# Will this change to a Trainium2 kernel pass its check?

The kernel runs 3 model parts in a row (tinystar, lstm, stablelm) on the 8 cores of one Trainium2 chip. It is written with Tile and Bass and kept as a source tree under src/, which a build step joins into one file. The check builds it, runs it in the instruction-level simulator with the race detector on, and compares the outputs with a reference. The source before the change passes.

## The change

~~~diff
--- a/src/common/consts.py
+++ b/src/common/consts.py
@@ -1,6 +1,6 @@
 import concourse.bass as bass
 from src.common.order import Section
-from src.common.types import BF16, F32, P, Alu
+from src.common.types import BF16, F32, P, Act, Alu
 class Consts:
     def __init__(self, lanes, arena):
         nc = lanes.nc
@@ -13,6 +13,7 @@
         ident32 = scratch.take("ident32", [P, P], F32)
         count = scratch.take("count8", [P, 8], F32)
         self.pid = nc.partition_id()
+        self.spark = region.take("spark", [P, 1], F32)
         self.loaded = lanes.dma("consts")
         with Section(lanes, "consts") as s:
             n = s.pool.mark(nc.gpsimd.iota(count[:], [[1, 8]], base=0, channel_multiplier=0, allow_small_or_imprecise_dtypes=True))
@@ -20,10 +21,13 @@
             s.load(self.loaded, self.core[:], count[:, bass.ds(self.pid, 1)], self.core, count)
             n = s.pool.mark(nc.gpsimd.memset(ident32[:], 0.0))
             s.pool.wait(s.pool, n)
-            n = s.pool.mark(nc.gpsimd.affine_select(ident32[:], ident32[:], [[-1, P]], Alu.not_equal, 1.0, base=0, channel_multiplier=1))
+            made = s.pool.mark(nc.gpsimd.affine_select(ident32[:], ident32[:], [[-1, P]], Alu.not_equal, 1.0, base=0, channel_multiplier=1))
             s.dve.mark(nc.vector.memset(self.ones[:], 1.0))
-            s.dve.mark(nc.vector.memset(self.minus_half[:], -0.5))
-            s.dve.wait(s.pool, n)
+            n = s.dve.mark(nc.vector.memset(self.minus_half[:], -0.5))
+            s.act.wait(s.dve, n)
+            s.act.mark(nc.scalar.activation(self.spark[:], self.minus_half[:], Act.Exp))
+            s.done(s.act, self.spark, self.minus_half)
+            s.dve.wait(s.pool, made)
             s.dve.mark(nc.vector.tensor_copy(self.ident[:], ident32[:]))
             s.done(s.pool, count, ident32)
             s.done(s.dve, self.ident, self.ones, self.minus_half, ident32)
--- a/src/duet.py
+++ b/src/duet.py
@@ -37,16 +37,19 @@
     def spread(self, s):
         n = heads.rotate(s, self.sl)
         heads.spread(s, self.arena, self.c, self.sl, n)
+    def warm(self, n):
+        return lambda s: cell.warm(s, self.arena, self.c, self.ls, n)
     def pieces(self):
+        low, high = (0, 1), (2, 3)
         return (
-            (self.pump(1), self.second_drive, self.own_inputs(0), self.turn(3), self.by_step(2), self.by_step(3)),
-            (self.pump(1), self.own_inputs(1), self.drive(1, range(4)), self.turn(3)),
-            (self.pump(1), self.project(0), self.first_rows, self.turn(4), self.by_step(4)),
-            (self.pump(1), self.by_step(5), self.own_inputs(2), self.drive(2, range(4)), self.statistics, self.turn(3)),
-            (self.pump(1), self.turned, self.by_step(6), self.turn(4)),
-            (self.pump(1), self.by_step(7), self.own_inputs(3), self.drive(3, range(4)), self.qkv(0), self.turn(2)),
-            (self.pump(1), self.qkv(1), self.project(1), self.turn(4)),
-            (self.pump(1), self.spread, self.project(2), self.turn(5)),
+            (self.pump(1), self.second_drive, self.own_inputs(0), self.by_step(2), self.by_step(3), self.drive(1, low), self.turn(2), self.warm(4)),
+            (self.pump(1), self.own_inputs(1), self.drive(1, high), self.turn(4), self.warm(6)),
+            (self.pump(1), self.project(0), self.first_rows, self.by_step(4), self.turn(4), self.warm(6)),
+            (self.pump(1), self.by_step(5), self.own_inputs(2), self.drive(2, low), self.drive(2, high), self.statistics, self.turn(3), self.warm(4)),
+            (self.pump(1), self.turned, self.by_step(6), self.turn(4), self.warm(6)),
+            (self.pump(1), self.by_step(7), self.own_inputs(3), self.drive(3, low), self.drive(3, high), self.qkv(0), self.warm(4)),
+            (self.pump(1), self.qkv(1), self.project(1), self.turn(4), self.warm(4)),
+            (self.pump(1), self.spread, self.project(2), self.turn(4), self.warm(6)),
         )
     def run(self, x, send_outputs):
         lanes, arena, c, ls, sl = self.lanes, self.arena, self.c, self.ls, self.sl
@@ -85,7 +88,8 @@
                     d.take(g)
                 d.finish(half)
         for half in range(2):
-            self.exchange.gather(sl.mixall[:, :, :, half * 64:half * 64 + 64], sl.mixt[half][:], "R p u b -> S p R u b")
-        output.run(lanes, arena, sl)
+            self.exchange.gather(sl.mixall[half][:].rearrange("p r u b -> p r (u b)"), sl.mixt[half][:].rearrange("p u b -> p (u b)"))
+        for half in range(2):
+            output.run(lanes, arena, sl, half)
         self.exchange.gather(sl.y2all[:], sl.y2[:])
 
--- a/src/lstm/cell.py
+++ b/src/lstm/cell.py
@@ -31,6 +31,11 @@
                 first = s.pe.mark(last)
     s.done(s.pe, p.w_back, arena.pairs[i % 2], at=s.pe.mark(last))
     return first, s.pe.n
+def warm(s, arena, c, p, n):
+    s.claim(s.pe, 7)
+    for _ in range(n):
+        last = s.lanes.nc.tensor.matmul(arena.bank(7), lhsT=c.ident[:], rhs=p.w_back[:, 0, :], start=True, stop=True)
+    s.done(s.pe, p.w_back, c.ident, arena.pairs[3], at=s.pe.mark(last))
 def advance(s, arena, p, i, t, ready):
     nc, gates = s.lanes.nc, gates_of(arena, i)
     view = gates.rearrange("p (q n) -> p q n", n=PITCH)[:, :, t * SEQS:(t + 1) * SEQS]
--- a/src/schedule.py
+++ b/src/schedule.py
@@ -24,18 +24,19 @@
     slots = ts.slots.tensors
     w_back, w_in, h0a, h0b, c0, *rest = lstm_load.loads(ins, c, ls)
     start = [w_v.over(slots[6]), w_in.over(slots[0]), w_back.over(slots[1]), h0a.over(slots[0]), h0b.over(slots[1]), c0.over(slots[6]), *rest]
-    return [*first, *second[:3], *second[3:9], w_q, w_k, *keys[:2], *second[9:], *keys[2:5], *start, *keys[5:], *values, w_o]
+    wkv, w_q1, w_o1 = second[:3]
+    return [*first, *keys[:2], wkv, w_q1, w_o1, *second[3:9], w_q, w_k, *keys[2:4], *second[9:], *keys[4:7], *start, keys[7], *values, w_o]
 def run(tc, ins, outs):
     nc = tc.nc
     arena, lanes = Arena(nc), Lanes(tc)
     ts, ls, sl = TinystarPlan(arena), LstmPlan(arena), StablelmPlan(arena)
-    y0all = nc.dram_tensor("y0all", [P, 8, D], BF16)
-    y1all = nc.dram_tensor("y1all", [SEQS, 8, STEPS * P], BF16)
+    y0all = nc.dram_tensor("y0all", [P, 8, D], BF16, addr_space="Shared")
+    y1all = nc.dram_tensor("y1all", [SEQS, 8, STEPS * P], BF16, addr_space="Shared")
     c = Consts(lanes, arena)
     stream = Stream(lanes)
     stream.add(all_loads(ins, c, ts, ls, sl))
     keys = Keys(lanes, arena, c, sl)
-    buffers = [*(t[:] for t in (*ts.kvall, *ls.xt, *ls.state, sl.x, sl.mixall, sl.y2all)), y0all[:, :, :], y1all[:, :, :]]
+    buffers = [*(t[:] for t in (*ts.kvall, *ls.xt, *ls.state, sl.x, *sl.mixall, sl.y2all)), y0all[:, :, :], y1all[:, :, :]]
     vectors = lanes.dma("sl_vectors")
     with Exchange(tc, SENDS, buffers) as exchange:
         def between():
--- a/src/stablelm/attend.py
+++ b/src/stablelm/attend.py
@@ -17,7 +17,7 @@
             keys = p.keys[b // CHUNK]
             for pair in range(2):
                 at = (2 * (b % PER) + pair) * 8
-                last = nc.tensor.matmul(ps[:, at:at + 8], lhsT=keys[:, b % CHUNK, pair * P:(pair + 1) * P], rhs=p.qx[:, b, :],
+                last = nc.tensor.matmul(ps[:, at:at + 8], lhsT=keys[:, b % CHUNK, pair * P:(pair + 1) * P], rhs=p.qx[:, :, b],
                                         start=at == 0, stop=at == 504, skip_group_check=True)
         self.scored[g] = s.pe.mark(last)
         s.done(s.pe, p.qx, self.arena.pairs[g // 2], *p.keys[2 * g:2 * g + 2])
@@ -60,7 +60,7 @@
         s.dve.mark(nc.vector.transpose(p.back[:, g, :], p.weights[:, g, :]))
         s.dve.wait_self()
         src = p.back[:, g, :].rearrange("p (r s b) -> p r s b", r=2, s=2)
-        out = p.px[g][:].rearrange("p b r (h s) -> p h r s b", s=2)
+        out = p.px[g][:].rearrange("p r (h s) b -> p h r s b", s=2)
         for h, (lane, do) in enumerate(((s.act, nc.scalar.copy), (s.dve, nc.vector.tensor_copy)) * 2):
             rows = slice(h * PER, (h + 1) * PER)
             lane.wait(s.dve, s.dve.n if lane is s.act and h == 0 else 0)
@@ -78,7 +78,7 @@
             values, at = p.values[b // CHUNK], b % PER * 8
             s.arrived(s.pe, values)
             for pair in range(2):
-                last = nc.tensor.matmul(ps[:, at:at + 8], lhsT=values[:, b % CHUNK, pair * P:(pair + 1) * P], rhs=p.px[g][:, b % PER, pair, :],
+                last = nc.tensor.matmul(ps[:, at:at + 8], lhsT=values[:, b % CHUNK, pair * P:(pair + 1) * P], rhs=p.px[g][:, pair, :, b % PER],
                                         start=at == 0 and pair == 0, stop=b % PER == PER - 1 and pair == 1, skip_group_check=True)
         self.mixed[g] = s.pe.mark(last)
         s.done(s.pe, p.px[g], self.arena.pairs[2 + g // 2], *p.values[2 * g:2 * g + 2])
--- a/src/stablelm/heads.py
+++ b/src/stablelm/heads.py
@@ -84,7 +84,7 @@
         lane.wait(s.pe, k)
         lane.wait(s.dve, n)
         src = ps[:, 0:2 * P].rearrange("p (h b) -> p h b", b=BATCH)
-        out = p.qx[:].rearrange("p b (h s) -> p s h b", s=2)
+        out = p.qx[:].rearrange("p (h s) b -> p s h b", s=2)
         for t in range(2):
             rows = slice(t * E, (t + 1) * E)
             lane.mark(do(out[rows, t, 2 * u:2 * u + 2], src[rows]))
--- a/src/stablelm/output.py
+++ b/src/stablelm/output.py
@@ -1,15 +1,16 @@
 from src.common.order import Section
 from src.common.types import P, Alu
 from src.stablelm.config import KT, OWN
-def run(lanes, arena, p):
+def run(lanes, arena, p, half):
     nc = lanes.nc
-    with Section(lanes, "output") as s:
-        ps = arena.bank(4)[:, 0:OWN]
+    rows = slice(half * 64, half * 64 + 64)
+    with Section(lanes, f"output{half}") as s:
+        ps = arena.bank(4 + half)[rows, 0:OWN]
         for k in range(KT):
-            last = nc.tensor.matmul(ps, lhsT=p.mixall[:, k // 2, k % 2, :], rhs=p.w_o[:, k, :], start=k == 0, stop=k == KT - 1)
+            last = nc.tensor.matmul(ps, lhsT=p.mixall[half][:, k // 2, k % 2, :], rhs=p.w_o[:, k, :], start=k == 0, stop=k == KT - 1)
         n = s.pe.mark(last)
         s.dve.wait(s.pe, n)
-        s.dve.mark(nc.vector.tensor_tensor(p.y2[:], p.xown[:], ps, Alu.add))
-        s.done(s.pe, p.w_o, p.mixall, arena.pairs[2])
+        s.dve.mark(nc.vector.tensor_tensor(p.y2[rows, :], p.xown[rows, :], ps, Alu.add))
+        s.done(s.pe, p.w_o, p.mixall[half], arena.pairs[2])
         s.done(s.dve, p.y2, p.xown, arena.pairs[2])
 
--- a/src/stablelm/plan.py
+++ b/src/stablelm/plan.py
@@ -31,14 +31,14 @@
         self.qkv = early.take("sl_qkv", [P, 3 * OWN], F32)
         self.rot = early.take("sl_rot", [P, 2, 8 * 2 * ROT], F32)
         self.qd = early.take("sl_qd", [P, HEADS, P], BF16)
-        self.qx = early.take("sl_qx", [P, BATCH, 8], BF16)
+        self.qx = early.take("sl_qx", [P, 8, BATCH], BF16)
         self.xn = arena.region("act", skip=43904).take("sl_xn", [P, HALF], BF16)
         late = arena.region("act", skip=12 * KB)
         self.quarters = late.take("sl_quarters", [P, GROUPS, P], F32)
         self.turned = late.take("sl_turned", [P, GROUPS, P], F32)
         self.back = late.take("sl_back", [P, GROUPS, P], BF16)
         self.weights = late.take("sl_weights", [P, GROUPS, P], BF16)
-        self.px = [late.take(f"sl_px{g}", [P, PER, 2, 8], BF16) for g in range(GROUPS)]
+        self.px = [late.take(f"sl_px{g}", [P, 2, 8, PER], BF16) for g in range(GROUPS)]
         self.y2all = late.take("sl_y2all", [P, 8, OWN], BF16)
         self.ht = arena.region("act", skip=26112).take("sl_ht", [P, KT, P], BF16)
         late = arena.region("act", skip=26112)
@@ -48,5 +48,5 @@
         self.mixt = [late.take(f"sl_mixt{i}", [P, 2, P // 2], BF16) for i in range(2)]
         self.y2 = late.take("sl_y2", [P, OWN], BF16)
         self.conv = late.take("sl_conv", [P, 2, P], F32)
-        self.mixall = late.take("sl_mixall", [P, 8, 2, P], BF16)
+        self.mixall = [late.take(f"sl_mixall{i}", [P, 8, 2, P // 2], BF16) for i in range(2)]
 
--- a/src/tinystar/layers.py
+++ b/src/tinystar/layers.py
@@ -14,5 +14,5 @@
             between()
         else:
             before_last()
-        ffn.run(lanes, arena, c, p, l, stream, ((1, 4), (1, 16))[l])
+        ffn.run(lanes, arena, c, p, l, stream, ((1, 6), (1, 14))[l])
 
--- a/src/tinystar/start.py
+++ b/src/tinystar/start.py
@@ -32,6 +32,7 @@
     nc = lanes.nc
     gap = arena.region("act", skip=36 * 1024).take("gap", [P, 2 * P], F32)
     gaps(nc, gap)
+    rows_beyond(nc, p)
     tokens, vectors = lanes.dma("tokens"), [lanes.dma(f"vectors{l}") for l in range(LAYERS)]
     with Section(lanes, "start") as s:
         load.first(s, ins, c, p, tokens)
@@ -48,7 +49,6 @@
         s.done(s.dve, arena.pairs[2])
     return gap, vectors
 def later(lanes, arena, c, p, ins, gap, vectors):
-    rows_beyond(lanes.nc, p)
     with Section(lanes, "masks") as s:
         masks(s, arena, c, p, gap)
         load.vectors(s, ins, p, 1, vectors[1])
~~~

## Review

The change touches the constants, the duet pieces, the load order and the attention layouts. How does a Section turn claim, done, wait and mark into real ordering?

~~~text
$ cat -n src/common/order.py | sed -n '1,61p'
1	class Lane:
2	    def __init__(self, engine, sem):
3	        self.engine, self.sem, self.n, self.seen = engine, sem, 0, {}
4	    def mark(self, inst, by=1):
5	        inst.then_inc(self.sem, by)
6	        self.n += by
7	        return self.n
8	    def wait(self, other, n):
9	        if n > self.seen.get(other, 0):
10	            self.engine.wait_ge(other.sem, n)
11	            self.seen[other] = n
12	    def wait_self(self):
13	        self.wait(self, self.n)
14	class Lanes:
15	    def __init__(self, tc):
16	        nc = tc.nc
17	        self.tc, self.nc = tc, nc
18	        self.pe = Lane(nc.tensor, tc.alloc_semaphore("lane_pe"))
19	        self.act = Lane(nc.scalar, tc.alloc_semaphore("lane_act"))
20	        self.dve = Lane(nc.vector, tc.alloc_semaphore("lane_dve"))
21	        self.pool = Lane(nc.gpsimd, tc.alloc_semaphore("lane_pool"))
22	        self.sp = Lane(nc.sync, None)
23	        self.dmas = []
24	    def dma(self, name):
25	        lane = Lane(None, self.tc.alloc_semaphore(name))
26	        self.dmas.append(lane)
27	        return lane
28	class Section:
29	    def __init__(self, lanes, name):
30	        self.lanes, self.name, self.keys, self.credits, self.arrivals = lanes, name, {}, {}, {}
31	        self.pe, self.act, self.dve, self.pool, self.sp = lanes.pe, lanes.act, lanes.dve, lanes.pool, lanes.sp
32	    def _all(self):
33	        return [self.pe, self.act, self.dve, self.pool, self.sp, *self.lanes.dmas]
34	    def __enter__(self):
35	        for lane in self._all():
36	            lane.n, lane.seen = 0, {}
37	        self.guard = self.lanes.tc.tile_critical(name=self.name, done=self.keys)
38	        self.guard.__enter__()
39	        return self
40	    def done(self, lane, *tensors, at=None):
41	        self.keys.setdefault((lane.sem, lane.n if at is None else at), []).extend(t[:] for t in tensors)
42	    def give(self, what, lane, n=None):
43	        self.credits.setdefault(what, []).append((lane, lane.n if n is None else n))
44	    def claim(self, lane, *what):
45	        for one in what:
46	            for other, n in self.credits.pop(one, ()):
47	                lane.wait(other, n)
48	    def arrived(self, lane, tensor):
49	        for dma, n in self.arrivals.get(tensor.name, ()):
50	            lane.wait(dma, n)
51	    def load(self, lane, out, in_, *tensors, engine=None):
52	        n = lane.mark((engine or self.lanes.nc.sync).dma_start(out=out, in_=in_), 16)
53	        if tensors:
54	            self.done(lane, *tensors)
55	        return n
56	    def __exit__(self, *args):
57	        if args[0] is None:
58	            for lane in self._all():
59	                if lane.n:
60	                    self.keys.setdefault((lane.sem, lane.n), [])
61	        return self.guard.__exit__(*args)
~~~

The change rewrites the pieces of src/duet.py. In which order do the pieces, the turns and the attention run there?

~~~text
$ cat -n src/duet.py | sed -n '1,80p'
1	from src.common import norm
2	from src.common.order import Section
3	from src.lstm import cell, project, start, steps
4	from src.stablelm import attend, heads, load, output
5	class Duet:
6	    def __init__(self, lanes, arena, c, ls, sl, keys, stream, exchange):
7	        self.lanes, self.arena, self.c, self.ls, self.sl, self.stream, self.exchange = lanes, arena, c, ls, sl, stream, exchange
8	        self.keys = keys
9	        self.own = [lanes.dma(f"own{i}") for i in range(5)]
10	    def turn(self, n):
11	        return lambda s: self.keys.turn(s, n)
12	    def pump(self, n):
13	        return lambda s: self.stream.pump(s, n)
14	    def drive(self, i, quarters, step=(0, 1)):
15	        return lambda s: cell.drive(s, self.arena, self.c, self.ls, i, quarters, step)
16	    def second_drive(self, s):
17	        s.pe.wait(s.dve, 2)
18	        self.drive(0, range(4), (1,))(s)
19	    def by_step(self, n):
20	        return lambda s: s.give(("inputs", n // 2), s.dve, cell.by_step(s, s.dve, self.ls, n // 2, n % 2))
21	    def own_inputs(self, i):
22	        def piece(s):
23	            s.sp.wait(s.dve, s.dve.n)
24	            project.own_columns(s, self.c, self.ls, i, self.own[i])
25	        return piece
26	    def project(self, i):
27	        return lambda s: project.pair(s, self.arena, self.c, self.ls, i, 7)
28	    def first_rows(self, s):
29	        project.first_rows(s, self.arena, self.c, self.ls, 6)
30	    def statistics(self, s):
31	        heads.statistics(s, self.sl)
32	        load.own_input(s, self.c, self.sl, self.own[4])
33	    def turned(self, s):
34	        heads.turned(s, self.arena, self.c, self.sl)
35	    def qkv(self, part):
36	        return lambda s: heads.project(s, self.arena, self.c, self.sl, part)
37	    def spread(self, s):
38	        n = heads.rotate(s, self.sl)
39	        heads.spread(s, self.arena, self.c, self.sl, n)
40	    def pieces(self):
41	        return (
42	            (self.pump(1), self.second_drive, self.own_inputs(0), self.turn(3), self.by_step(2), self.by_step(3)),
43	            (self.pump(1), self.own_inputs(1), self.drive(1, range(4)), self.turn(3)),
44	            (self.pump(1), self.project(0), self.first_rows, self.turn(4), self.by_step(4)),
45	            (self.pump(1), self.by_step(5), self.own_inputs(2), self.drive(2, range(4)), self.statistics, self.turn(3)),
46	            (self.pump(1), self.turned, self.by_step(6), self.turn(4)),
47	            (self.pump(1), self.by_step(7), self.own_inputs(3), self.drive(3, range(4)), self.qkv(0), self.turn(2)),
48	            (self.pump(1), self.qkv(1), self.project(1), self.turn(4)),
49	            (self.pump(1), self.spread, self.project(2), self.turn(5)),
50	        )
51	    def run(self, x, send_outputs):
52	        lanes, arena, c, ls, sl = self.lanes, self.arena, self.c, self.ls, self.sl
53	        start.turned(lanes, arena, c, ls, x, self.exchange)
54	        start.start_state(lanes, arena, c, ls)
55	        with Section(lanes, "wait") as s:
56	            self.keys.turn(s, 4)
57	        for n, pieces in enumerate(self.pieces()):
58	            steps.run(lanes, arena, c, ls, n, self.exchange, pieces)
59	            if n == 2:
60	                self.exchange.gather(sl.x[:], ls.first[:])
61	            if n == 3:
62	                norm.power(lanes, c, sl)
63	        with Section(lanes, "last_rows") as s:
64	            self.stream.pump(s, len(self.stream.loads) - self.stream.sent)
65	            self.keys.turn(s, 32 - self.keys.next)
66	            self.project(3)(s)
67	        send_outputs()
68	        with Section(lanes, "decode") as s:
69	            d = attend.Decode(s, arena, c, sl)
70	            d.prepare()
71	            for g in range(4):
72	                d.scores(g)
73	            for g in range(4):
74	                d.rows(g)
75	                d.top(g)
76	                if g:
77	                    d.spread(g - 1)
78	                d.weigh(g)
79	            d.spread(3)
80	            for half in range(2):
~~~

order.py lines 44 to 47 show that claim pops the credits and waits only for the lanes that gave them. The hazards named are warm on bank 7 over a live bank, and the key order. What do cell.drive, by_step and advance touch?

~~~text
$ cat -n src/lstm/cell.py | sed -n '1,54p'
1	from src.common.types import P, Act, Alu
2	from src.lstm.config import CELL, FORGET, FT, IN, KT, OUT, PER, PITCH, SEQS
3	def gates_of(arena, i):
4	    return arena.bank(2 * (i % 2), 2)
5	def by_step(s, lane, p, i, t):
6	    src = p.xt[2 * i + t]
7	    view = src[:].rearrange("p r (f b) -> p f b r", f=FT)
8	    do = {s.dve: s.lanes.nc.vector.tensor_copy, s.act: s.lanes.nc.scalar.copy, s.pool: s.lanes.nc.gpsimd.tensor_copy}[lane]
9	    n = lane.mark(do(p.xs[i][:, t].rearrange("p f (b r) -> p f b r", r=8), view))
10	    s.done(lane, p.xs[i], src)
11	    return n
12	def drive(s, arena, c, p, i, quarters, steps=(0, 1)):
13	    nc, gates = s.lanes.nc, gates_of(arena, i)
14	    s.claim(s.pe, ("inputs", i), ("gates", i % 2))
15	    for q in quarters:
16	        out = gates[:, q * PITCH + steps[0] * SEQS:q * PITCH + (steps[-1] + 1) * SEQS]
17	        for k in range(KT):
18	            nc.tensor.matmul(out, lhsT=p.w_in[:, k, q * P:(q + 1) * P], rhs=p.xs[i][:, steps[0]:steps[-1] + 1, k % FT, :], start=i > 0 and q % 2 == 0 and k == 0, stop=False,
19	                             skip_group_check=True)
20	        last = nc.tensor.matmul(out, lhsT=p.b_in[:, q * P:(q + 1) * P], rhs=c.ones[:, 0:len(steps) * SEQS], start=False, stop=False,
21	                                skip_group_check=True)
22	    s.done(s.pe, p.w_in, p.b_in, p.xs[i], c.ones, arena.pairs[i % 2], at=s.pe.mark(last))
23	def back(s, arena, p, i, t, state):
24	    nc, gates = s.lanes.nc, gates_of(arena, i)
25	    for q in (IN, FORGET, OUT, CELL):
26	        at = q * PITCH + t * SEQS
27	        for k in range(KT):
28	            last = nc.tensor.matmul(gates[:, at:at + SEQS], lhsT=p.w_back[:, k, q * P:(q + 1) * P], rhs=state[:, k, :], start=i + t == 0 and q % 2 == 0 and k == 0,
29	                                    stop=k == KT - 1, skip_group_check=True)
30	            if q == IN and k == 0:
31	                first = s.pe.mark(last)
32	    s.done(s.pe, p.w_back, arena.pairs[i % 2], at=s.pe.mark(last))
33	    return first, s.pe.n
34	def advance(s, arena, p, i, t, ready):
35	    nc, gates = s.lanes.nc, gates_of(arena, i)
36	    view = gates.rearrange("p (q n) -> p q n", n=PITCH)[:, :, t * SEQS:(t + 1) * SEQS]
37	    old, new = p.cell[t], p.cell[1 - t]
38	    s.act.wait(s.pe, ready)
39	    sig = s.act.mark(nc.scalar.activation(p.gate[:, 0:3, :], view[:, 0:3, :], Act.Sigmoid))
40	    tan = s.act.mark(nc.scalar.activation(p.gate[:, CELL, :], view[:, CELL, :], Act.Tanh))
41	    s.give(("gates", i % 2), s.act, tan)
42	    s.dve.wait(s.act, sig)
43	    s.dve.mark(nc.vector.tensor_tensor(p.prod[:, 1, :], p.gate[:, FORGET, :], old[:], Alu.mult))
44	    s.dve.wait(s.act, tan)
45	    s.dve.mark(nc.vector.tensor_tensor(p.prod[:, 0, :], p.gate[:, IN, :], p.gate[:, CELL, :], Alu.mult))
46	    s.dve.wait_self()
47	    n = s.dve.mark(nc.vector.tensor_tensor(new[:], p.prod[:, 0, :], p.prod[:, 1, :], Alu.add))
48	    s.act.wait(s.dve, n)
49	    n = s.act.mark(nc.scalar.activation(p.prod[:, 0, :], new[:], Act.Tanh))
50	    s.dve.wait(s.act, n)
51	    s.done(s.act, p.prod, new)
52	    s.dve.mark(nc.vector.tensor_tensor(p.send[t][:], p.gate[:, OUT, :], p.prod[:, 0, :], Alu.mult))
53	    s.done(s.dve, p.gate, p.prod, p.send[t], *p.cell)
54	    s.done(s.act, p.gate, arena.pairs[i % 2])
~~~

cell.py lines 14 to 22 show that drive claims inputs and gates of i and starts a bank only at even q, so the low and high split keeps both start flags; lines 34 to 54 give the cell update. How does steps.run place the pieces around back and advance, and what is already counted on DVE there?

~~~text
$ cat -n src/lstm/steps.py | sed -n '1,26p'
1	from src.common.order import Section
2	from src.lstm import cell
3	from src.lstm.config import EARLY, STEPS
4	from src.lstm.start import send_inputs
5	def run(lanes, arena, c, p, n, exchange, pieces):
6	    i, t = divmod(n, 2)
7	    with Section(lanes, f"step{n}") as s:
8	        if n == 0:
9	            state = p.h0t
10	            first, ready = cell.back(s, arena, p, 0, 0, state)
11	            for k in range(2):
12	                cell.by_step(s, s.dve, p, 0, k)
13	            s.pe.wait(s.dve, 1)
14	            cell.drive(s, arena, c, p, 0, range(4), (0,))
15	            first = ready = s.pe.n
16	        else:
17	            state = p.state[(n - 1) // 2]
18	            first, ready = cell.back(s, arena, p, i, t, state[:, (n - 1) % 2])
19	        s.done(s.pe, state)
20	        cell.advance(s, arena, p, i, t, ready)
21	        s.sp.wait(s.pe, first)
22	        for piece in pieces:
23	            piece(s)
24	    exchange.gather(p.state[i][:, t], p.send[t][:])
25	    if EARLY + n < STEPS:
26	        send_inputs(p, exchange, EARLY + n)
~~~

steps.py lines 7 to 23 show a step's Section, with two by_step marks of steps.py on DVE only at n equal to 0 and every piece after advance. How does the stream queue, order, send and credit its loads, and what does a load wait for when it lands over an older tensor?

~~~text
$ cat -n src/common/stream.py | sed -n '1,42p'
1	RING = 10
2	class Load:
3	    def __init__(self, tensor, *copies):
4	        self.tensor, self.copies, self.names = tensor, copies, [tensor.name]
5	    def over(self, *tensors):
6	        self.names += [t.name for t in tensors]
7	        return self
8	class Slots:
9	    def __init__(self, tensors):
10	        self.tensors, self.put, self.got = tensors, 0, 0
11	    def free(self, s, *tensors):
12	        s.done(s.pe, *tensors)
13	        for t in tensors:
14	            s.give(t.name, s.pe)
15	    def load(self, view):
16	        self.put += 1
17	        t = self.tensors[(self.put - 1) % len(self.tensors)]
18	        return Load(t, (t[:], view))
19	    def halves(self, low, high):
20	        load = self.load(low)
21	        half = load.tensor.shape[0] // 2
22	        return Load(load.tensor, (load.tensor[0:half], low), (load.tensor[half:], high))
23	    def take(self):
24	        self.got += 1
25	        return self.tensors[(self.got - 1) % len(self.tensors)]
26	class Stream:
27	    def __init__(self, lanes):
28	        self.lanes = lanes
29	        self.rings = [lanes.dma(f"ring{i}") for i in range(RING)]
30	        self.loads, self.sent = [], 0
31	    def add(self, loads):
32	        self.loads += loads
33	    def pump(self, s, n=1):
34	        for load in self.loads[self.sent:self.sent + n]:
35	            lane = self.rings[self.sent % RING]
36	            s.sp.wait(lane, lane.n)
37	            s.claim(s.sp, *load.names)
38	            for out, in_ in load.copies:
39	                s.load(lane, out, in_)
40	            s.done(lane, load.tensor)
41	            s.arrivals.setdefault(load.tensor.name, []).append((lane, lane.n))
42	            self.sent += 1
~~~

src/schedule.py builds the list of loads and its lines are changed. Which slots do the named loads take over, and where are the key loads sent relative to the other loads?

~~~text
$ cat -n src/schedule.py | sed -n '1,56p'
1	from src.common.arena import Arena
2	from src.common.consts import Consts
3	from src.common.exchange import Exchange
4	from src.common.order import Lanes, Section
5	from src.common.stream import Stream
6	from src.common.types import BF16, P
7	from src.duet import Duet
8	from src.lstm import load as lstm_load
9	from src.lstm.config import SEQS, STEPS
10	from src.lstm.plan import Plan as LstmPlan
11	from src.stablelm import load as stablelm_load
12	from src.stablelm.keys import Keys
13	from src.stablelm.plan import Plan as StablelmPlan
14	from src.tinystar import layers as tinystar
15	from src.tinystar import load as tinystar_load
16	from src.tinystar.config import D
17	from src.tinystar.plan import Plan as TinystarPlan
18	SENDS = 2 + STEPS + STEPS + 1 + 2 + 2 + 1
19	def all_loads(ins, c, ts, ls, sl):
20	    first, second = tinystar_load.loads(ins, ts, 0), tinystar_load.loads(ins, ts, 1)
21	    keys = stablelm_load.cache(sl.keys, ins["stablelm_k_past"])
22	    values = stablelm_load.cache(sl.values, ins["stablelm_v_past"], 2)
23	    w_q, w_k, w_v, w_o = stablelm_load.weights(ins, sl)
24	    slots = ts.slots.tensors
25	    w_back, w_in, h0a, h0b, c0, *rest = lstm_load.loads(ins, c, ls)
26	    start = [w_v.over(slots[6]), w_in.over(slots[0]), w_back.over(slots[1]), h0a.over(slots[0]), h0b.over(slots[1]), c0.over(slots[6]), *rest]
27	    return [*first, *second[:3], *second[3:9], w_q, w_k, *keys[:2], *second[9:], *keys[2:5], *start, *keys[5:], *values, w_o]
28	def run(tc, ins, outs):
29	    nc = tc.nc
30	    arena, lanes = Arena(nc), Lanes(tc)
31	    ts, ls, sl = TinystarPlan(arena), LstmPlan(arena), StablelmPlan(arena)
32	    y0all = nc.dram_tensor("y0all", [P, 8, D], BF16)
33	    y1all = nc.dram_tensor("y1all", [SEQS, 8, STEPS * P], BF16)
34	    c = Consts(lanes, arena)
35	    stream = Stream(lanes)
36	    stream.add(all_loads(ins, c, ts, ls, sl))
37	    keys = Keys(lanes, arena, c, sl)
38	    buffers = [*(t[:] for t in (*ts.kvall, *ls.xt, *ls.state, sl.x, sl.mixall, sl.y2all)), y0all[:, :, :], y1all[:, :, :]]
39	    vectors = lanes.dma("sl_vectors")
40	    with Exchange(tc, SENDS, buffers) as exchange:
41	        def between():
42	            with Section(lanes, "sl_small") as s:
43	                stablelm_load.small(s, ins, sl, vectors)
44	        def before_last():
45	            with Section(lanes, "sl_columns") as s:
46	                stablelm_load.columns(s, arena, c, sl, 4)
47	        tinystar.run(lanes, arena, c, ts, stream, exchange, ins, between, before_last)
48	        def send_outputs():
49	            exchange.gather(y0all[:, :, :], ls.y0[:])
50	            exchange.gather(y1all[:, :, :], ls.y1[:].rearrange("b s u -> b (s u)"))
51	            nc.sync.dma_start(out=outs[0].rearrange("(i c) d -> i c d", c=8), in_=y0all[:, :, :])
52	            for n in range(STEPS):
53	                rows = outs[1][n * SEQS:(n + 1) * SEQS, :].rearrange("b (r u) -> b r u", u=P)
54	                nc.sync.dma_start(out=rows, in_=y1all[:, :, n * P:(n + 1) * P])
55	        Duet(lanes, arena, c, ls, sl, keys, stream, exchange).run(ts.x, send_outputs)
56	    nc.sync.dma_start(out=outs[2][:, :], in_=sl.y2all[:].rearrange("b r n -> b (r n)"))
~~~

stream.py lines 33 to 42 show that pump sends the next loads by count, with SP waiting for the count of the load's own ring (line 36) and for credits of the same Section (line 37); schedule.py line 27 holds the old order and the change moves two key loads ahead of the second layer. Where is pump called and by how many, so that each load can be placed in its Section?

~~~text
$ grep -rnE 'pump|\.take\(\)|\.free\(|\.halves\(|slots\.load|stream' src
src/duet.py:6:    def __init__(self, lanes, arena, c, ls, sl, keys, stream, exchange):
src/duet.py:7:        self.lanes, self.arena, self.c, self.ls, self.sl, self.stream, self.exchange = lanes, arena, c, ls, sl, stream, exchange
src/duet.py:12:    def pump(self, n):
src/duet.py:13:        return lambda s: self.stream.pump(s, n)
src/duet.py:42:            (self.pump(1), self.second_drive, self.own_inputs(0), self.turn(3), self.by_step(2), self.by_step(3)),
src/duet.py:43:            (self.pump(1), self.own_inputs(1), self.drive(1, range(4)), self.turn(3)),
src/duet.py:44:            (self.pump(1), self.project(0), self.first_rows, self.turn(4), self.by_step(4)),
src/duet.py:45:            (self.pump(1), self.by_step(5), self.own_inputs(2), self.drive(2, range(4)), self.statistics, self.turn(3)),
src/duet.py:46:            (self.pump(1), self.turned, self.by_step(6), self.turn(4)),
src/duet.py:47:            (self.pump(1), self.by_step(7), self.own_inputs(3), self.drive(3, range(4)), self.qkv(0), self.turn(2)),
src/duet.py:48:            (self.pump(1), self.qkv(1), self.project(1), self.turn(4)),
src/duet.py:49:            (self.pump(1), self.spread, self.project(2), self.turn(5)),
src/duet.py:64:            self.stream.pump(s, len(self.stream.loads) - self.stream.sent)
src/tinystar/layers.py:3:def run(lanes, arena, c, p, stream, exchange, ins, between, before_last):
src/tinystar/layers.py:4:    gap, vectors = start.run(lanes, arena, c, p, stream, ins)
src/tinystar/layers.py:10:        attend.run(lanes, arena, c, p, l, stream, (7, 10)[l])
src/tinystar/layers.py:17:        ffn.run(lanes, arena, c, p, l, stream, ((1, 4), (1, 16))[l])
src/tinystar/start.py:31:def run(lanes, arena, c, p, stream, ins):
src/tinystar/start.py:38:        stream.pump(s, 2)
src/tinystar/project.py:46:    p.slots.free(s, w)
src/tinystar/project.py:57:        queries(s, arena, p, l, p.slots.take(), tiles)
src/tinystar/plan.py:1:from src.common.stream import Slots
src/tinystar/ffn.py:35:                p.slots.free(s, weights[t // 6])
src/tinystar/ffn.py:43:def run(lanes, arena, c, p, l, stream, loads):
src/tinystar/ffn.py:46:        w_o = p.slots.take()
src/tinystar/ffn.py:48:        p.slots.free(s, w_o)
src/tinystar/ffn.py:49:        stream.pump(s, loads[0])
src/tinystar/ffn.py:57:        ups = [p.slots.take() for _ in range(4)]
src/tinystar/ffn.py:61:        stream.pump(s, loads[1])
src/tinystar/ffn.py:62:        downs = [p.slots.take() for _ in range(4)]
src/tinystar/ffn.py:64:        p.slots.free(s, *downs)
src/tinystar/attend.py:135:def run(lanes, arena, c, p, l, stream, loads):
src/tinystar/attend.py:140:        stream.pump(s, loads)
src/tinystar/load.py:2:from src.common.stream import Load
src/tinystar/load.py:42:    loads = [p.slots.load(view("tinystar_w_q")), p.slots.halves(w_o[0], w_o[1])]
src/tinystar/load.py:43:    return loads + [p.slots.load(up[:, :, b * D:(b + 1) * D]) for b in range(4)] + [p.slots.load(down[b]) for b in range(4)]
src/schedule.py:5:from src.common.stream import Stream
src/schedule.py:35:    stream = Stream(lanes)
src/schedule.py:36:    stream.add(all_loads(ins, c, ts, ls, sl))
src/schedule.py:47:        tinystar.run(lanes, arena, c, ts, stream, exchange, ins, between, before_last)
(44 lines in all)
~~~

The pumps before step 0 are 2 in start.py line 38, 7 and 10 in layers.py line 10, then the two ffn counts, of which the change makes 1, 6 and 1, 14. What is the exact list of loads of one layer, and which of them does the slot ring place?

~~~text
$ cat -n src/tinystar/load.py | sed -n '1,45p'
1	import concourse.bass as bass
2	from src.common.stream import Load
3	from src.common.types import P, Alu
4	from src.tinystar.config import B_A, B_KV, B_M, B_Q, B_UP, D, E, G_A, G_M, HEADS, KT, SCALE
5	def first(s, ins, c, p, lane):
6	    view = ins["tinystar_x"].rearrange("(i c) d -> i c d", c=8)[:, bass.ds(c.pid, 1), :]
7	    return s.load(lane, p.xn[:], view.rearrange("i c d -> i (c d)"), p.xn)
8	def key_value_weights(ins, p, l):
9	    view = lambda name: ins[name][l, :, :].rearrange("(p k) n -> p k n", k=KT)
10	    return Load(p.wkv[l], (p.wkv[l][:, :, 0:E], view("tinystar_w_k")), (p.wkv[l][:, :, E:P], view("tinystar_w_v")))
11	def vectors(s, ins, p, l, lane):
12	    load = lambda out, in_: s.load(lane, out, in_, engine=None if l else s.lanes.nc.scalar)
13	    for at, name in ((G_A, "g_a"), (B_A, "b_a"), (G_M, "g_m"), (B_M, "b_m")):
14	        load(p.vec16[l][:, at:at + KT], ins["tinystar_" + name][l, :].rearrange("(p k) -> p k", k=KT))
15	    load(p.vec16[l][:, B_UP:B_Q].rearrange("p (b k) -> p b k", k=KT), ins["tinystar_b_up"][l, :].rearrange("(b p k) -> p b k", p=P, k=KT))
16	    heads = ins["tinystar_b_q"][l, :].rearrange("(h e) -> h e", e=E)
17	    for h, name in enumerate(("b_k", "b_v")):
18	        cols = slice(h * E, (h + 1) * E)
19	        load(p.vrows[l][0:HEADS, cols], heads)
20	        load(p.vrows[l][HEADS:HEADS + 1, cols], ins["tinystar_" + name][l:l + 1, :])
21	    for h, name in enumerate(("b_o", "b_down")):
22	        load(p.rows[l][0:1, h * D:(h + 1) * D], ins["tinystar_" + name][l:l + 1, :])
23	    s.done(lane, p.vrows[l], p.rows[l], p.vec16[l])
24	def vector_columns(s, arena, c, p, l, bank, lane):
25	    nc = s.lanes.nc
26	    n = HEADS + 1
27	    ps = arena.bank16(bank)[:, 0:n]
28	    s.pe.wait(lane, lane.n)
29	    k = s.pe.mark(nc.tensor.transpose(ps, p.vrows[l][:], c.ident[0:n, 0:n]))
30	    s.done(s.pe, p.vrows[l])
31	    s.dve.wait(lane, lane.n)
32	    s.dve.mark(nc.vector.tensor_copy(p.vec[l][:, 0:B_Q], p.vec16[l][:]))
33	    s.dve.wait(s.pe, k)
34	    s.dve.mark(nc.vector.tensor_scalar(p.vec[l][:, B_Q:B_KV], ps[:, 0:HEADS], SCALE, None, Alu.mult))
35	    s.dve.mark(nc.vector.tensor_copy(p.vec[l][:, B_KV:B_KV + 1], ps[:, HEADS:n]))
36	    s.done(s.dve, p.vec[l], p.vec16[l])
37	def blocks(ins, p, l):
38	    view = lambda name: ins[name][l, :, :].rearrange("(p k) n -> p k n", k=KT)
39	    up = view("tinystar_w_up")
40	    down = ins["tinystar_w_down"][l, :, :].rearrange("(b p k) n -> b p k n", p=P, k=KT)
41	    w_o = ins["tinystar_w_o"][l, :, :].rearrange("(u k e) n -> u e k n", u=2, e=E)
42	    loads = [p.slots.load(view("tinystar_w_q")), p.slots.halves(w_o[0], w_o[1])]
43	    return loads + [p.slots.load(up[:, :, b * D:(b + 1) * D]) for b in range(4)] + [p.slots.load(down[b]) for b in range(4)]
44	def loads(ins, p, l):
45	    return [key_value_weights(ins, p, l), *blocks(ins, p, l)]
~~~

The slot counts work out: load.py lines 42 to 45 make 11 loads per layer, so ffn.py line 61 with 6 sends the last down block, keys 0 and 1 and the three second loads, and attend 10 and 1 follow. Open now is bank 7 under warm: which banks do project, rotate and spread use, and are they given back?

~~~text
$ cat -n src/stablelm/heads.py | sed -n '18,96p'
18	            i = k % 4
19	            norm.scale(s, lane, p.ht[:, k, :], ps[:, i * P:(i + 1) * P], p.vec[:, k:k + 1], p.vec[:, KT + k:KT + k + 1])
20	        s.give(6 + h, lane)
21	        s.done(lane, p.ht, p.vec, arena.pairs[3])
22	    s.done(s.pe, p.xn, c.ident, arena.pairs[3])
23	def project(s, arena, c, p, part):
24	    nc = s.lanes.nc
25	    s.claim(s.pe, 6 + part)
26	    for n in ((0, 1), (2,))[part]:
27	        ps = arena.bank(6 + part)[:, n % 2 * OWN:(n % 2 + 1) * OWN]
28	        for k in range(KT):
29	            nc.tensor.matmul(ps, lhsT=p.ht[:, k, :], rhs=p.w[n][:, k, :], start=n != 1 and k == 0, stop=False, skip_group_check=True)
30	        bias = p.bias[:, n * OWN:(n + 1) * OWN]
31	        last = nc.tensor.matmul(ps, lhsT=c.ones[:, 0:P], rhs=bias, start=False, stop=True, skip_group_check=True)
32	        s.done(s.pe, p.w[n], at=s.pe.mark(last))
33	    lane, do = (s.dve, nc.vector.tensor_copy) if part else (s.act, nc.scalar.copy)
34	    lane.wait(s.pe, s.pe.n)
35	    cols = slice(0, 2 * OWN) if part == 0 else slice(2 * OWN, 3 * OWN)
36	    s.give(6 + part, lane, lane.mark(do(p.qkv[:, cols], arena.bank(6 + part)[:, 0:cols.stop - cols.start])))
37	    s.done(s.pe, p.ht, p.bias, c.ones, arena.pairs[3])
38	    s.done(lane, p.qkv, arena.pairs[3])
39	def rotate(s, p):
40	    nc = s.lanes.nc
41	    x = p.qkv[:, 0:2 * OWN].rearrange("p (h t r) -> p h t r", h=2 * HEADS, r=ROT)[:, :, 0:2, :]
42	    a, b = (p.rot[:, i, :].rearrange("p (h t r) -> p h t r", t=2, r=ROT) for i in range(2))
43	    s.dve.mark(nc.vector.tensor_tensor(a, x, p.cs[:, 0:2, :].unsqueeze(1).to_broadcast([P, 2 * HEADS, 2, ROT]), Alu.mult))
44	    for t in range(2):
45	        one = p.cs[:, 2 + t:3 + t, :].to_broadcast([P, 2 * HEADS, ROT])
46	        s.dve.mark(nc.vector.tensor_tensor(b[:, :, t, :], x[:, :, 1 - t, :], one, Alu.mult))
47	    s.dve.wait_self()
48	    n = s.dve.mark(nc.vector.tensor_tensor(x, a, b, Alu.add))
49	    s.dve.wait_self()
50	    q, k = p.qkv[:, 0:OWN], p.qkv[:, OWN:2 * OWN]
51	    s.dve.mark(nc.vector.tensor_tensor(k, q, k, Alu.mult))
52	    s.dve.wait_self()
53	    s.dve.mark(nc.vector.tensor_reduce(p.stat[:, 7, :], k.rearrange("p (h e) -> p h e", e=E), axis=Axis.X, op=Alu.add))
54	    s.act.wait(s.dve, n)
55	    for t in range(2):
56	        n = s.act.mark(nc.scalar.copy(p.qd[:, :, t * E:(t + 1) * E], q.rearrange("p (h e) -> p h e", e=E)))
57	    s.done(s.dve, p.qkv, p.rot, p.cs)
58	    s.done(s.act, p.qkv, p.qd)
59	    return n
60	def regroup(s, p, ps, values, out, picks, rows=slice(0, P)):
61	    nc, n = s.lanes.nc, rows.stop - rows.start
62	    spread = p.conv[:, picks, 0:n].rearrange("p (c j) -> p c j", j=PER)
63	    cols = n // PER
64	    first = rows.start // PER
65	    wide = values[:, first:first + cols].unsqueeze(2).to_broadcast([P, cols, PER])
66	    k = s.dve.mark(nc.vector.tensor_tensor(spread, wide, p.place[:].unsqueeze(1).to_broadcast([P, cols, PER]), Alu.mult))
67	    s.pe.wait(s.dve, k)
68	    k = s.pe.mark(nc.tensor.matmul(ps[rows, 0:GROUPS], lhsT=p.conv[:, picks, 0:n], rhs=p.quarter[:], start=True, stop=True))
69	    s.dve.wait(s.pe, k)
70	    k = s.dve.mark(nc.vector.tensor_copy(out[rows], ps[rows, 0:GROUPS]))
71	    s.done(s.pe, p.conv, p.quarter)
72	    s.done(s.dve, p.conv, p.place, p.stat)
73	    return k
74	def spread(s, arena, c, p, ready):
75	    nc = s.lanes.nc
76	    n = s.dve.mark(nc.vector.memset(p.qx[:], 0.0))
77	    s.pe.wait(s.act, ready)
78	    for u, (lane, do) in enumerate(((s.dve, nc.vector.tensor_copy), (s.act, nc.scalar.copy))):
79	        ps = arena.bank16(6 + u)
80	        s.claim(s.pe, 6 + u)
81	        for i in range(2):
82	            last = nc.tensor.transpose(ps[:, i * P:(i + 1) * P], p.qd[:, 2 * u + i, :], c.ident[:])
83	        k = s.pe.mark(last)
84	        lane.wait(s.pe, k)
85	        lane.wait(s.dve, n)
86	        src = ps[:, 0:2 * P].rearrange("p (h b) -> p h b", b=BATCH)
87	        out = p.qx[:].rearrange("p b (h s) -> p s h b", s=2)
88	        for t in range(2):
89	            rows = slice(t * E, (t + 1) * E)
90	            lane.mark(do(out[rows, t, 2 * u:2 * u + 2], src[rows]))
91	        s.give(6 + u, lane)
92	        s.done(lane, p.qx, arena.pairs[3])
93	    s.claim(s.pe, 6)
94	    s.dve.wait_self()
95	    s.give(6, s.dve, regroup(s, p, arena.bank(6), p.stat[:, 7, :], p.stat[:, 0, :], 0))
96	    s.done(s.pe, p.qd, c.ident, arena.pairs[3])
~~~

The banks in heads.py are one part of the hazard on bank 7; src/lstm/project.py is another. Which banks do pair and first_rows write, who reads them afterwards, and is the bank given back before a later warm writes it?

~~~text
$ cat -n src/lstm/project.py | sed -n '1,35p'
1	import concourse.bass as bass
2	from src.common.types import P, Alu
3	from src.lstm.config import FT, KT, SEQS
4	def own_columns(s, c, p, i, lane):
5	    src = p.xs[i][:, :, bass.ds(c.pid % FT, 1), :].rearrange("p t f b -> p t (f b)")
6	    s.load(lane, p.xown[:, 2 * i:2 * i + 2, :], src, p.xown, p.xs[i])
7	def pair(s, arena, c, p, i, bank):
8	    nc = s.lanes.nc
9	    ps = arena.bank(bank)[:, 0:2 * SEQS]
10	    s.claim(s.pe, bank)
11	    for k in range(KT):
12	        last = nc.tensor.matmul(ps, lhsT=p.w_own[:, k, :], rhs=p.state[i][:, :, k, :], start=k == 0, stop=k == KT - 1)
13	    n = s.pe.mark(last)
14	    s.dve.wait(s.pe, n)
15	    n = s.dve.mark(nc.vector.scalar_tensor_tensor(p.yt[:].rearrange("p t b -> p (t b)"), ps, p.b_own[:, 0:1],
16	                                                  p.xown[:, 2 * i:2 * i + 2, :].rearrange("p t b -> p (t b)"), Alu.add, Alu.add))
17	    s.pe.wait(s.dve, n)
18	    ps = arena.bank16(bank)[0:SEQS, 0:2 * P]
19	    for t in range(2):
20	        last = nc.tensor.transpose(ps[:, t * P:(t + 1) * P], p.yt[:, t, :], c.ident[:])
21	    n = s.pe.mark(last)
22	    s.act.wait(s.pe, n)
23	    s.give(bank, s.act, s.act.mark(nc.scalar.copy(p.y1[:, 2 * i:2 * i + 2, :].rearrange("p t u -> p (t u)"), ps)))
24	    s.done(s.pe, p.w_own, p.state[i], p.yt, c.ident, arena.pairs[bank // 2])
25	    s.done(s.dve, p.yt, p.b_own, p.xown, arena.pairs[bank // 2])
26	    s.done(s.act, p.y1, arena.pairs[bank // 2])
27	def first_rows(s, arena, c, p, bank):
28	    nc = s.lanes.nc
29	    ps = arena.bank16(bank)[:, 0:P]
30	    s.claim(s.pe, bank)
31	    n = s.pe.mark(nc.tensor.transpose(ps, p.yt[:].rearrange("p t b -> p (t b)")[:, 0:P], c.ident[:]))
32	    s.dve.wait(s.pe, n)
33	    s.give(bank, s.dve, s.dve.mark(nc.vector.tensor_copy(p.first[:], ps)))
34	    s.done(s.pe, p.yt)
35	    s.done(s.dve, p.first)
~~~

heads.py lines 25 to 38 and 79 to 96 and project.py lines 10 to 23 give bank 7 back before the warm that follows, so claim(7) orders those. Still open is the length of the start list in schedule.py line 26: how many loads does src/lstm/load.py return, so that 41 sent loads cover it?

~~~text
$ cat -n src/lstm/load.py | sed -n '1,18p'
1	import concourse.bass as bass
2	from src.common.stream import Load
3	from src.common.types import P
4	from src.lstm.config import GATES, HID
5	def gate_columns(pid, w, src):
6	    view = src.rearrange("(k p) (g c u) -> p g c k u", p=P, g=4, c=8)
7	    return Load(w, *((w[:, :, q * P:(q + 1) * P], view[:, g, bass.ds(pid, 1), :, :].rearrange("p c k u -> p (c k) u")) for q, g in enumerate(GATES)))
8	def own(pid, view):
9	    return view[:, bass.ds(pid, 1)]
10	def loads(ins, c, p):
11	    bias = ins["lstm_b_in"].rearrange("(o g c u) -> o g c u", o=1, g=4, c=8)
12	    b_in = Load(p.b_in, *((p.b_in[:, q * P:(q + 1) * P], bias[:, g, bass.ds(c.pid, 1), :].rearrange("o c u -> o (c u)")) for q, g in enumerate(GATES)))
13	    c0 = own(c.pid, ins["lstm_c0"].rearrange("b (c u) -> b c u", c=8)).rearrange("b c u -> b (c u)")
14	    b_row = own(c.pid, ins["lstm_b_o"].rearrange("(o c n) -> o c n", o=1, c=8)).rearrange("o c n -> o (c n)")
15	    w_own = own(c.pid, ins["lstm_w_o"].rearrange("(k p) (c u) -> p c k u", p=P, c=8)).rearrange("p c k u -> p (c k) u")
16	    h0 = [Load(t, (t[:], ins["lstm_h0"][:, i * HID // 2:(i + 1) * HID // 2])) for i, t in enumerate(p.h0)]
17	    return [gate_columns(c.pid, p.w_back, ins["lstm_w_back"]), gate_columns(c.pid, p.w_in, ins["lstm_w_in"]), *h0, Load(p.c0, (p.c0[:], c0)),
18	            Load(p.b_row, (p.b_row[:], b_row)), b_in, Load(p.w_own, (p.w_own[:], w_own))]
~~~

lstm load.py lines 17 and 18 return eight loads, so the start list has nine: 11 + 2 + 3 + 6 + 2 + 2 + 2 + 3 + 9 + 1 is 41, and the values keep their steps. Warm in step 4 leans on turned: how do lines 1 to 22 of heads.py give bank 7, by which lane and at which count?

~~~text
$ cat -n src/stablelm/heads.py | sed -n '1,22p'
1	from src.common import norm
2	from src.common.types import P, Act, Alu, Axis
3	from src.stablelm.config import BATCH, E, EPS, GROUPS, HALF, HEADS, KT, OWN, PER, ROT
4	def halves(p):
5	    x = p.x[:].rearrange("b r n -> b (r n)")
6	    return [x[:, h * 512:(h + 1) * 512] for h in range(2)]
7	def statistics(s, p):
8	    norm.stats(s, halves(p), p, EPS)
9	    s.done(s.dve, p.x)
10	def turned(s, arena, c, p):
11	    ready = [norm.centre(s, p.xn[:, h * 512:(h + 1) * 512], x, p) for h, x in enumerate(halves(p))]
12	    s.done(s.dve, p.mv, p.rstd, p.xn, p.x)
13	    for h, lane in enumerate((s.dve, s.act)):
14	        ps = arena.bank16(6 + h)
15	        n = norm.turn(s, c, 6 + h, ps, [p.xn[:, k * P:(k + 1) * P] for k in range(4 * h, 4 * h + 4)], ready[h])
16	        lane.wait(s.pe, n)
17	        for k in (*range(4 * h, 4 * h + 4), *range(8 + 4 * h, 12 + 4 * h)):
18	            i = k % 4
19	            norm.scale(s, lane, p.ht[:, k, :], ps[:, i * P:(i + 1) * P], p.vec[:, k:k + 1], p.vec[:, KT + k:KT + k + 1])
20	        s.give(6 + h, lane)
21	        s.done(lane, p.ht, p.vec, arena.pairs[3])
22	    s.done(s.pe, p.xn, c.ident, arena.pairs[3])
~~~

heads.py lines 13 to 21 have ACT give bank 7 at its own count, so warm in step 4 waits for the reads. The hazards on bank 7 and loads are closed by lines, while the hazard of the Shared tensors stays open. Does the changed kernel pass the check?

## Verdict

1. The change adds warm products on bank 7, splits the drives, reorders key loads, splits mixall and output, and makes y0all and y1all Shared.
2. Bank 7: project.py line 23 and heads.py lines 20, 36 and 91 give it back at the reader's count; warm claims it, and pairs[3] is listed across Sections. Closed.
3. Gates: cell.py line 18 starts a bank at even q, so low and high each start their own bank. In step 0 the inputs credit of duet.py line 20 makes PE wait for by_step. Closed.
4. Loads: load.py line 45 gives 11 per layer. Before step 0, old and new pumps both send 2+7+1+10+1+20=41 (4+16 or 6+14). The new list holds 11+2+3+6+2+2+2+3+9+1=41 up to the last key, so values keep their steps. The first ffn still sends the three second loads. Closed.
5. Heaviest risk, open: doubled writes to Shared tensors. It likely passes.

Forecast: passes.

## The check

~~~text
tile_stack_tinystar_lstm_stablelm.py: 32 modules, 1476 lines
Relative error of output 0 in the simulator: 4.693e-03
Relative error of output 1 in the simulator: 4.932e-03
Relative error of output 2 in the simulator: 6.082e-03
1 passed
~~~

## What the pass rests on

The check passed, and the sent-load count of 6 in the first ffn is the choice that carries the reordered key loads. With 4 it would stop before the second layer's query weights. In which Section does src/tinystar/project.py read its slot, and does any arrival wait stand before that read?

~~~text
$ cat -n src/tinystar/project.py | sed -n '22,59p'
22	        last = s.lanes.nc.tensor.matmul(out, lhsT=weights(k), rhs=p.ht[:, k, :], start=k == 0, stop=k == KT - 1)
23	    return s.pe.mark(last)
24	def keys_values(s, arena, p, l, tiles):
25	    out = arena.bank(0)[:, 0:P]
26	    n = chain(s, out, lambda k: p.wkv[l][:, k, :], p, tiles)
27	    s.dve.wait(s.pe, n)
28	    s.dve.mark(s.lanes.nc.vector.tensor_scalar(p.kv[:], out, p.vec[l][:, B_KV:B_KV + 1], None, Alu.add))
29	    s.done(s.dve, p.kv, arena.pairs[0])
30	    s.done(s.pe, p.wkv[l], arena.pairs[0])
31	def queries(s, arena, p, l, w, tiles):
32	    nc = s.lanes.nc
33	    for n in range(HEADS // 2):
34	        out = arena.bank(2 + n)[:, 0:P]
35	        ready = chain(s, out, lambda k: w[:, k, n * P:(n + 1) * P], p, tiles)
36	        for half, lane in enumerate((s.act, s.dve)):
37	            h, rows = 2 * n + half, slice(half * E, (half + 1) * E)
38	            dst = p.qt[0:E, h // PER, :].rearrange("p (m h i) -> p m h i", h=PER, i=ROWS)[:, :, h % PER, :]
39	            src, bias = out[rows].rearrange("p (m i) -> p m i", i=ROWS), p.vec[l][rows, B_Q + h:B_Q + h + 1]
40	            lane.wait(s.pe, ready)
41	            if half:
42	                lane.mark(nc.vector.tensor_scalar(dst, src, SCALE, bias, Alu.mult, Alu.add))
43	            else:
44	                lane.mark(nc.scalar.activation(dst, src, Act.Identity, bias=bias, scale=SCALE))
45	            s.done(lane, arena.pairs[1 + n // 2])
46	    p.slots.free(s, w)
47	    s.done(s.pe, p.ht, *arena.pairs[1:])
48	    s.done(s.dve, p.qt, p.vec[l])
49	    s.done(s.act, p.qt, p.vec[l])
50	def run(lanes, arena, c, p, l):
51	    norm.power(lanes, c, p)
52	    with Section(lanes, f"project{l}") as s:
53	        tiles = normed(s, arena, c, p, l, G_A, B_A)
54	        s.done(s.dve, p.mv, p.xn, *p.x)
55	        keys_values(s, arena, p, l, tiles)
56	        s.done(s.pe, p.xn, c.ident)
57	        queries(s, arena, p, l, p.slots.take(), tiles)
58	        s.done(s.dve, p.ht, p.rstd)
59	        s.done(s.act, p.ht)
~~~

The Section of the query projection is in project.py; the next sender of loads is the attention. At which point of its own Section does src/tinystar/attend.py pump its 10 loads?

~~~text
$ cat -n src/tinystar/attend.py | sed -n '133,166p'
133	        s.done(s.act, p.vt, p.wide, *p.pt, b45, b67)
134	        s.done(s.dve, p.qt, p.mix, p.top, p.inv, p.diag, p.wide, b01, b23, b45, b67)
135	def run(lanes, arena, c, p, l, stream, loads):
136	    with Section(lanes, f"attend{l}") as s:
137	        a = Attend(s, arena, c, p, l)
138	        a.score(0)
139	        s.sp.wait(s.pe, a.scored[0])
140	        stream.pump(s, loads)
141	        a.top(0)
142	        for n in range(1, 4):
143	            a.score(n)
144	            a.top(n)
145	            if n == 1:
146	                a.keys()
147	        a.base(0)
148	        for g in range(GROUPS):
149	            for j in range(JT):
150	                a.turn(g, j)
151	                a.weigh(g, j)
152	                if j:
153	                    a.mix(g, j - 1)
154	                if j == 0 and g:
155	                    a.invert(g - 1)
156	                if j == 3 and g:
157	                    a.divide(g - 1)
158	                if j % 2 and g + 1 < GROUPS:
159	                    a.score(4 * (g + 1) + j // 2)
160	                    a.top(4 * (g + 1) + j // 2)
161	            if g + 1 < GROUPS:
162	                a.base(g + 1)
163	            a.mix(g, JT - 1)
164	        a.invert(GROUPS - 1)
165	        a.divide(GROUPS - 1)
166	        a.finish()
~~~

The order of the Sections of a layer is in src/tinystar/layers.py. Does the query projection of the second layer come before the attention's pump and after the first ffn, with nothing sent between them?

~~~text
$ cat -n src/tinystar/layers.py | sed -n '1,18p'
1	from src.tinystar import attend, ffn, project, start
2	from src.tinystar.config import E, LAYERS
3	def run(lanes, arena, c, p, stream, exchange, ins, between, before_last):
4	    gap, vectors = start.run(lanes, arena, c, p, stream, ins)
5	    for l in range(LAYERS):
6	        project.run(lanes, arena, c, p, l)
7	        exchange.gather(p.kvall[l][:], p.kv[:])
8	        if l == 0:
9	            start.later(lanes, arena, c, p, ins, gap, vectors)
10	        attend.run(lanes, arena, c, p, l, stream, (7, 10)[l])
11	        if l == 0:
12	            start.second_vectors(lanes, arena, c, p)
13	            lanes.nc.gpsimd.memset(p.qt[E:E + 1, :, :], 0.0)
14	            between()
15	        else:
16	            before_last()
17	        ffn.run(lanes, arena, c, p, l, stream, ((1, 6), (1, 14))[l])
~~~

project.py line 57 takes the query slot in Section project1 with no arrival wait, and layers.py lines 5 to 17 place it after the first ffn and before the pump of attend.py line 140. Does restoring the old counts 4 and 16, with the new key order kept, make the kernel fail, and by which kind of failure?

The count 6 for the first ffn carries layer 1's query weights past the two key loads now ahead of them. With 4, the loads sent end at 2+7+1+4=14: 11 of layer 0, keys 0 and 1, and the key and value weights. Section project1 then reads slot ts_w3 while it still holds an up block of layer 0. The attention's 10 loads then put both the query weights and down block 1 into ts_w3 with no wait between the two on their different rings.

~~~diff
--- a/src/tinystar/layers.py
+++ b/src/tinystar/layers.py
@@ -14,5 +14,5 @@
             between()
         else:
             before_last()
-        ffn.run(lanes, arena, c, p, l, stream, ((1, 6), (1, 14))[l])
+        ffn.run(lanes, arena, c, p, l, stream, ((1, 4), (1, 16))[l])
 
~~~

The check should fail: likely a RaceCondition between two loads into ts_w3 in attend1, since the query weights and down block 1 land there unordered; if none is raised, output 0 should have wrong values.

~~~text
tile_stack_tinystar_lstm_stablelm.py: 32 modules, 1476 lines
E   concourse.bass_interp.WorkerRaceCondition: Worker process crashed during simulation: 1 (exit code 1), 2 (exit code 1), 3 (exit code 1), 4 (exit code 1), 5 (exit code 1), 6 (exit code 1), 7 (exit code 1), 8 (exit code 1)
E   Worker 1 raised bass_rust.RaceCondition: Single-core race (core 0)
E   WRITE(timed_kernel/ts_w3_134) without proper synchronization with prior op WRITE(timed_kernel/ts_w3_134) that updates ring4 to 32, but this WRITE only waited on ring4 >= 16. Both are SDMA packets (numbered per (queue, engine) ring, over the whole run, in the order their producers registered them): prior is packets on HWDGE queue of SP (qSPDynamicHW) engines 0,1,2,3,4,5,6,7,8,9,10,11,12,13,14,15 (#39 on engine 0); current is packets on HWDGE queue of SP (qSPDynamicHW) engines 0,1,2,3,4,5,6,7,8,9,10,11,12,13,14,15 (#47 on engine 0): same ring (engine 0), but no packet from #39 up to (not including) #47 carries DMB or WB, and a bit on the later packet itself orders nothing before it. Remedy: DMB or WB on the earlier packet (or one between them) if the producer can set it, else wait the earlier DMA's semaphore before issuing the later one.
E   Prior Instruction I-1304 :  SP DMACopy wait:S[Pool_88]>=11 out=[dt.bfloat16@timed_kernel/ts_w3_134_set:[[4608, 128], [1, 4608]]] in=[dt.bfloat16@tinystar_w_q_set+589824:[[4608, 128], [1, 4608]]] queue=qSPDynamicHW mode=Copy oob_is_err=True cce_op=AluOpType.bypass single_packet=False ant_dge_precooked=True  update:S[ring4]+=16 layer=timed_kernel
E   Current Instruction I-1312 :  SP DMACopy wait:S[ring1]>=32 out=[dt.bfloat16@timed_kernel/ts_w3_134_set:[[4608, 128], [1, 4608]]] in=[dt.bfloat16@tinystar_w_down_set+2949120:[[4608, 128], [1, 4608]]] queue=qSPDynamicHW mode=Copy oob_is_err=True cce_op=AluOpType.bypass single_packet=False ant_dge_precooked=True  update:S[ring1]+=16 layer=timed_kernel
E   Prior WRITE AP: PhysicalAccessPattern(ap=[[4608, 128], [1, 4608]], offset=0, dtype=dt.bfloat16, dynamic_ap_info=None, memref='timed_kernel/ts_w3_134', memsetref='timed_kernel/ts_w3_134_set', shape_register=None, bass_ap=None)
E   Current WRITE AP: PhysicalAccessPattern(ap=[[4608, 128], [1, 4608]], offset=0, dtype=dt.bfloat16, dynamic_ap_info=None, memref='timed_kernel/ts_w3_134', memsetref='timed_kernel/ts_w3_134_set', shape_register=None, bass_ap=None)
E   Shadow view of prior WRITE:783
E   Shadow view of current WRITE:783
E   Prior Instruction Traceback:
E     File "test_sim_stack_tinystar_lstm_stablelm.py", line 1161, in test_tile_stack_tinystar_lstm_stablelm
E       _rtest()
E     File "test_sim_stack_tinystar_lstm_stablelm.py", line 867, in test_tile_stack_tinystar_lstm_stablelm
E       _ret = tile_stack_tinystar_lstm_stablelm_kernel(tc, ins, outs)
E     File "src/main.py:9, in tile_stack_tinystar_lstm_stablelm_kernel
E       schedule__run(tc, ins, outs)
E     File "src/schedule.py:48, in schedule__run
E       tinystar_layers__run(lanes, arena, c, ts, stream, exchange, ins, between, before_last)
E     File "src/tinystar/layers.py:10, in tinystar_layers__run
E       tinystar_attend__run(lanes, arena, c, p, l, stream, (7, 10)[l])
E     File "src/tinystar/attend.py:140, in tinystar_attend__run
E       stream.pump(s, loads)
E     File "src/common/stream.py:39, in pump
E       s.load(lane, out, in_)
E     File "src/common/order.py:52, in load
E       n = lane.mark((engine or self.lanes.nc.sync).dma_start(out=out, in_=in_), 16)
E   Current Instruction Traceback:
E     File "test_sim_stack_tinystar_lstm_stablelm.py", line 1161, in test_tile_stack_tinystar_lstm_stablelm
E       _rtest()
E     File "test_sim_stack_tinystar_lstm_stablelm.py", line 867, in test_tile_stack_tinystar_lstm_stablelm
E       _ret = tile_stack_tinystar_lstm_stablelm_kernel(tc, ins, outs)
E     File "src/main.py:9, in tile_stack_tinystar_lstm_stablelm_kernel
E       schedule__run(tc, ins, outs)
E     File "src/schedule.py:48, in schedule__run
E       tinystar_layers__run(lanes, arena, c, ts, stream, exchange, ins, between, before_last)
E     File "src/tinystar/layers.py:10, in tinystar_layers__run
E       tinystar_attend__run(lanes, arena, c, p, l, stream, (7, 10)[l])
E     File "src/tinystar/attend.py:140, in tinystar_attend__run
E       stream.pump(s, loads)
E     File "src/common/stream.py:39, in pump
...
E     File "src/common/order.py:52, in load
E       n = lane.mark((engine or self.lanes.nc.sync).dma_start(out=out, in_=in_), 16)
E   caused by RuntimeError: in instruction I-1312: OpDebugInfo(OpDebugInfoData { op_name: None, tensorizer_id: None, filename: Some("tile_stack_tinystar_lstm_stablelm.py"), lineno: Some(101), bass_funcname: Some("common_order__Section.load"), kernel_name: Some("test_tile_stack_tinystar_lstm_stablelm:timed_kernel"), 
E   (The other workers' errors are in this exception's `raised`, and on stderr.)
1 failed
~~~

## Why

In schedule.py the change moves keys 0 and 1 ahead of layer 1's query weights, and layers.py raises the first ffn's count from 4 to 6. Layer 1's two loads of ts_w3 thus stay in separate Sections: the query weights go out in the first ffn, down block 1 in attend1. With counts 4 and 16 beside the new key order, both fell in attend1's pump, on ring4 and ring1, and the run ended in a RaceCondition between the two writes. That run bears out the count alone; it does not isolate warm's claim of bank 7, the Shared buffers or the split mixall. In both passing versions, the first ffn sent layer 1's query weights before attend1 sent the next block for that slot; the version sending both in attend1 failed.

Read before the verdict: src/common/order.py:1-61, src/duet.py:1-80, src/lstm/cell.py:1-54, src/lstm/steps.py:1-26, src/common/stream.py:1-42, src/schedule.py:1-56, src/tinystar/load.py:1-45, src/stablelm/heads.py:18-96, src/lstm/project.py:1-35, src/lstm/load.py:1-18, src/stablelm/heads.py:1-22.
